# Will this change to a Trainium2 kernel pass its check?

The kernel runs 3 model parts in a row (beit, qwen317, starcoder3) on the 8 cores of one Trainium2 chip. It is written with Tile and Bass and kept as a source tree under src/, which a build step joins into one file. The check builds it, runs it in the instruction-level simulator with the race detector on, and compares the outputs with a reference. The source before the change passes.

## The change

~~~diff
--- a/src/beit/load.py
+++ b/src/beit/load.py
@@ -2,7 +2,7 @@
 from src.beit.config import ORDER, SLOT, TILES
 from src.common.consts import VECS, column
 from src.common.kit import ADD, MUL
-WQKV, BV, TOEP, WO, WUP, FILL, WDOWN, END = 2, 8, 9, 10, 12, 13, 17, 18
+WQKV, BV, TOEP, WO, WUP, FILL, WDOWN, END = 2, 8, 9, 10, 12, 13, 20, 22
 X = (0, 1, 5, 6, 7)
 SEMS = ("b_pre", "b_ga", "b_own")
 OWN = 7 * 16
@@ -27,7 +27,8 @@
     for dst, src in out:
         k.nc.sync.dma_start(out=dst, in_=src).then_inc(k.sem["b_own"], 16)
 def down_load(k):
-    return [(k.sb("b_wdown")[:], rows(k, "beit_w_down"), MIXED)]
+    down = rows(k, "beit_w_down")
+    return [(k.sb("b_wdown")[:, m : m + 2, :], down[:, m : m + 2, :], MIXED) for m in (0, 2)]
 def by_eight(w):
     return w.rearrange("(p j) c -> p j c", j=8)
 def gains(k, engine):
--- a/src/beit/mlp.py
+++ b/src/beit/mlp.py
@@ -33,7 +33,8 @@
     g = int(a >= EARLY)
     t = a - GROUPS[g][0]
     if a == 0:
-        stream.landed(k, nc, load.WDOWN)
+        for n in (0, 1):
+            stream.landed(k, nc, load.WDOWN + n)
         nc.wait_ge(s["o_d"], RESIDUAL + 2 * TILES)
     for n in halves:
         beit, qwen = (("d_ed", "x_ed"), ("d_ea", "x_ea"))[n]
--- a/src/common/mlp.py
+++ b/src/common/mlp.py
@@ -37,7 +37,8 @@
     def part(c, m0, m1):
         for m in range(m0, m1):
             if c == 0 and a == 0:
-                stream.landed(k, nc, M.down_load + m)
+                for p in range(M.down_loads):
+                    stream.landed(k, nc, M.down_load + M.down_loads * m + p)
             bank = FIRST_BANK if c == 0 else 4 + c % 4
             mm = nc.matmul(k.bank(bank), k.sb("m_hid")[:, a, m, :], columns(k.sb(M.down)[:, m, :], M, c), start=m == 0, stop=m == 5)
         if m1 == 6:
--- a/src/common/stream.py
+++ b/src/common/stream.py
@@ -1,16 +1,21 @@
 from src.common.sems import RING
 RUN = 1024
+DEPTH = 3
 def names():
     return [f"ring{n}" for n in range(RING)]
-def issue(k, loads, first, first_short=1 << 30):
+def issue(k, loads, first, beside=False):
     sp = k.nc.sync
     for n, (out, src, credit) in enumerate(loads, first):
-        if n >= RING:
-            sp.wait_ge(k.sem[f"ring{n % RING}"], 16 * (n // RING))
-        long = n >= first_short and len(src.shape) == 2 and src.shape[1] > RUN
+        before = n - (DEPTH if beside else RING)
+        if before >= 0:
+            landed(k, sp, before)
+        long = beside and len(src.shape) == 2 and src.shape[1] > RUN
         for name, count in credit or ():
             sp.wait_ge(k.sem[name], count)
         sp.dma_start(out=out, in_=src, max_dma_last_dim=RUN if long else None).then_inc(k.sem[f"ring{n % RING}"], 16)
 def landed(k, engine, n):
     engine.wait_ge(k.sem[f"ring{n % RING}"], 16 * (n // RING + 1))
+def all_landed(k, engine, n):
+    for m in range(n - RING + 1, n + 1):
+        landed(k, engine, m)
 
--- a/src/qwen/load.py
+++ b/src/qwen/load.py
@@ -2,25 +2,27 @@
 from src.common.kit import MUL
 WQ = FILL
 WKV = WQ + 1
-WO = BEIT_END + 1
-WDOWN = WO + 3
-GATE_UP = (WKV + 2, BEIT_END, WO + 1, WO + 2)
+UP = BEIT_END + 4
+WO = UP + 8
+WDOWN = WO + 2
 END = WDOWN + 6
 SEMS = ("q_small_in", "q_gain")
 def projection(k, name, lo, n, credits):
     return k.sb("q_wqkv")[:, :, lo : lo + n], rows(k, f"qwen317_w_{name}"), credits
-def gate_up(k, n, half, credits):
-    at = slice(half * 8, half * 8 + 8)
+def gate_up(k, n, pair, credits):
+    at = slice(pair * 2, pair * 2 + 2)
     return k.sb("q_wgu")[:, at, n, :], rows(k, f"qwen317_w_{('gate', 'up')[n]}")[:, at, :], credits
 def first_loads(k):
-    out = [projection(k, "q", 0, 256, None), projection(k, "k", 256, 128, None), projection(k, "v", 384, 128, None), gate_up(k, 0, 0, None)]
+    out = [projection(k, "q", 0, 256, None), projection(k, "k", 256, 128, None), projection(k, "v", 384, 128, None)]
+    out += [gate_up(k, 0, t, None) for t in range(4)]
     assert len(out) == BEIT_WDOWN - FILL
     return out
 def loads(k):
-    normed, handed, added, joined = (("h_in1", 16),), (("y_in1", 16), ("ss_in1", 16)), (("o_in0", 16),), (("h2_in0", 16),)
-    out = [gate_up(k, 0, 1, MIXED), (k.sb("q_wo")[:], rows(k, "qwen317_w_o"), normed), gate_up(k, 1, 0, handed), gate_up(k, 1, 1, handed)]
+    handed, added, joined = (("y_in0", 16),), (("o_in0", 16),), (("h2_in0", 16),)
+    out = [gate_up(k, 0, t, MIXED) for t in range(4, 8)] + [gate_up(k, 1, t, handed) for t in range(8)]
+    out += [(k.sb("q_wo")[:, g, :], rows(k, "qwen317_w_o")[:, g, :], handed) for g in range(2)]
     down = rows(k, "qwen317_w_down")
-    out += [(k.sb("q_wdown")[:, m, :], down[:, m, :], (handed, added, joined)[m // 2]) for m in range(6)]
+    out += [(k.sb("q_wdown")[:, m, :], down[:, m, :], added if m < 2 else joined) for m in range(6)]
     assert len(out) == END - BEIT_END
     return out
 def small_sp(k):
--- a/src/qwen/mlp.py
+++ b/src/qwen/mlp.py
@@ -6,13 +6,12 @@
 from src.qwen.config import FT
 class M:
     arrived, gathered, input, tiles, order = "h2_in", "q_h2_all", "q_hx", FT, 0
-    down, down_load, part, recv = "q_wdown", load.WDOWN, "q_part", "q_recv"
+    down, down_load, down_loads, part, recv = "q_wdown", load.WDOWN, 1, "q_part", "q_recv"
     unit, half, first, chunks, blocks, sent = 0, 0, 0, 4, None, 32
 def up_pe(k, u, at=None):
     nc, s, a, c = k.nc.tensor, k.sem, u // CHUNKS, u % CHUNKS
     if u == 0:
-        for n in load.GATE_UP:
-            stream.landed(k, nc, n)
+        stream.all_landed(k, nc, load.WO - 1)
         nc.wait_ge(s["root"], ROOT_QMLP + 1)
     if u >= 2:
         nc.wait_ge(s["m_h"], u - 1)
--- a/src/qwen/oproj.py
+++ b/src/qwen/oproj.py
@@ -9,7 +9,8 @@
 def pe(k, a, c0=0, c1=4):
     nc, s = k.nc.tensor, k.sem
     if a == 0 and c0 == 0:
-        stream.landed(k, nc, load.WO)
+        for n in (0, 1):
+            stream.landed(k, nc, load.WO + n)
     nc.wait_ge(s["q_me"], a + 1)
     if a:
         nc.wait_ge(s["x_ed"], 2)
--- a/src/sections/first.py
+++ b/src/sections/first.py
@@ -148,6 +148,6 @@
     stream.issue(k, q_load.first_loads(k), b_load.FILL)
     q_load.small_sp(k)
     consts.loads(k, k.nc.sync, 2)
-    stream.issue(k, b_load.down_load(k), b_load.WDOWN)
-    stream.issue(k, q_load.loads(k), b_load.END, b_load.END)
+    stream.issue(k, b_load.down_load(k), b_load.WDOWN, True)
+    stream.issue(k, q_load.loads(k), b_load.END, True)
 
--- a/src/sections/second.py
+++ b/src/sections/second.py
@@ -22,7 +22,8 @@
     s_mlp.up_pe(k, 0)
     s_norm.rows_pe(k, 0)
     s_mlp.up_pe(k, 1, {12: lambda: mlp.turn_pe(k, S, 0)})
-    s_mlp.up_pe(k, 2, {4: lambda: s_norm.sum_pe(k, 1), 12: lambda: mlp.turn_pe(k, S, 1), 20: lambda: s_norm.total_pe(k, 1)})
+    s_mlp.up_pe(k, 2, {8: lambda: mlp.turn_pe(k, S, 1), 12: lambda: s_norm.sum_pe(k, 1)})
+    s_norm.total_pe(k, 1)
     mlp.down_pe(k, S, 0)
     s_norm.rows_pe(k, 1)
 def act(k):
@@ -101,7 +102,7 @@
     s_mlp.bias_pool(k, 1)
 def sp(k):
     sp = k.nc.sync
-    stream.issue(k, s_load.loads(k), s_load.WUP, s_load.WUP)
+    stream.issue(k, s_load.loads(k), s_load.WUP, True)
     for name, count in (("m_ed", 7), ("m_ea", 7), ("f_p", 6)):
         sp.wait_ge(k.sem[name], count)
     sp.nop().then_inc(k.sem["end2"], 1)
--- a/src/star/load.py
+++ b/src/star/load.py
@@ -2,24 +2,25 @@
 from src.common.mlp import CHUNKS
 from src.qwen.load import END as QWEN_END
 WUP = QWEN_END
-GROUP = 4
-BUP = WUP + 6
+GROUP, PARTS = 2, 3
+BUP = WUP + 12
 BDOWN = BUP + 1
 WDOWN = BDOWN + 1
-END = WDOWN + 2 * CHUNKS
+END = WDOWN + 2 * CHUNKS * PARTS
 def loads(k):
     out, up = [], rows(k, "starcoder3_w_up")
-    summed, normed, added = (("o_in1", 16), ("x_o", 8), ("p_sent", 32)), (("h2_in1", 16),), (("p_in0", 16),)
-    for n in range(6):
+    for n in range(12):
         at = slice(n * GROUP, (n + 1) * GROUP)
-        out.append((k.sb("s_wup")[:, at, :], up[:, at, :], (summed, summed, normed, normed, normed, added)[n]))
+        out.append((k.sb("s_wup")[:, at, :], up[:, at, :], (("o_in1", 16), ("x_o", 8), ("p_sent", 32))))
     out.append((k.sb("s_bup")[0:1, :], k.ins["starcoder3_b_up"][:].unsqueeze(0), (("m_o", 8),)))
     bias = k.ins["starcoder3_b_down"][:].rearrange("(j c) -> j c", j=8)
     out.append((k.sb("s_bd")[:], bias.unsqueeze(0).to_broadcast([16, 8, 384]), None))
     down = rows(k, "starcoder3_w_down")
-    windows = added, added, (("h3_in0", 16),), (("p_in1", 16),), (("m_u", 6),), None
+    windows = (("p_in0", 16),), (("h3_in0", 16),), (("m_u", 6),)
     for m in range(2 * CHUNKS):
-        out.append((k.sb("s_wdown")[:, m, :], down[:, m, :], windows[m]))
+        for n in range(PARTS):
+            at = slice(n * 1024, (n + 1) * 1024)
+            out.append((k.sb("s_wdown")[:, m, at], down[:, m, at], windows[m // 2]))
     assert len(out) == END - WUP
     return out
 
--- a/src/star/mlp.py
+++ b/src/star/mlp.py
@@ -14,7 +14,7 @@
     return min(n, 1), slice(lo * CHUNK_X, hi * CHUNK_X), BANK[n]
 class M:
     arrived, gathered, input, tiles, order = "h3_in", "s_h_all", "s_hx", FT, 8
-    down, down_load, part, recv = "s_wdown", load.WDOWN, "s_part", "s_recv"
+    down, down_load, down_loads, part, recv = "s_wdown", load.WDOWN, load.PARTS, "s_part", "s_recv"
     unit, half, first, chunks, blocks, sent = 6, 2, 8, 6, BLOCKS, 64
     before = 4
 def order_dve(k, a):
~~~

## Review

The diff moves the turn_pe, sum_pe and total_pe calls in src/sections/second.py and renumbers ring loads. Starting from that hunk, what orders do the engines follow in the second section?

~~~text
$ cat -n src/sections/second.py | sed -n '1,80p'
1	from src.beit import tail as b_tail
2	from src.common import exchange, mlp, stream
3	from src.common.counts import TABLE
4	from src.qwen import mlp as q_mlp
5	from src.qwen import oproj as q_oproj
6	from src.star import load as s_load
7	from src.star import mlp as s_mlp
8	from src.star import norm as s_norm
9	Q, S = q_mlp.M, s_mlp.M
10	def pe(k):
11	    q_mlp.up_pe(k, 0)
12	    q_oproj.sum_pe(k, 1)
13	    b_tail.late_pe(k)
14	    q_mlp.up_pe(k, 1, {8: lambda: mlp.turn_pe(k, Q, 0), 12: lambda: q_oproj.square_pe(k, 1)})
15	    q_mlp.up_pe(k, 2, {4: lambda: b_tail.rows_pe(k), 8: lambda: mlp.turn_pe(k, Q, 1)})
16	    k.nc.tensor.wait_ge(k.sem["t_a"], 5)
17	    mlp.down_pe(k, Q, 0)
18	    q_mlp.up_pe(k, 3)
19	    q_mlp.up_pe(k, 4, {8: lambda: mlp.turn_pe(k, Q, 3)})
20	    q_mlp.up_pe(k, 5, {0: lambda: s_norm.sum_pe(k, 0), 8: lambda: mlp.turn_pe(k, Q, 4), 12: lambda: s_norm.total_pe(k, 0)})
21	    mlp.down_pe(k, Q, 1)
22	    s_mlp.up_pe(k, 0)
23	    s_norm.rows_pe(k, 0)
24	    s_mlp.up_pe(k, 1, {12: lambda: mlp.turn_pe(k, S, 0)})
25	    s_mlp.up_pe(k, 2, {4: lambda: s_norm.sum_pe(k, 1), 12: lambda: mlp.turn_pe(k, S, 1), 20: lambda: s_norm.total_pe(k, 1)})
26	    mlp.down_pe(k, S, 0)
27	    s_norm.rows_pe(k, 1)
28	def act(k):
29	    k.warm("Silu", 3)
30	    q_mlp.up_act(k, 0)
31	    k.table(TABLE)
32	    q_oproj.rows_act(k, 1)
33	    k.warm("Silu", 6)
34	    q_mlp.up_act(k, 1)
35	    b_tail.rows_act(k)
36	    q_mlp.up_act(k, 2)
37	    mlp.down_act(k, Q, 0)
38	    q_mlp.up_act(k, 3)
39	    q_mlp.up_act(k, 4)
40	    s_norm.out_act(k, 0)
41	    k.table(TABLE)
42	    s_norm.root_act(k, 0)
43	    k.warm("Silu", 7)
44	    q_mlp.up_act(k, 5)
45	    mlp.down_act(k, Q, 1)
46	    k.warm("Gelu_apprx_tanh", 4)
47	    s_mlp.up_act(k, 0)
48	    s_norm.rows_act(k, 0)
49	    s_mlp.up_act(k, 1)
50	    s_norm.out_act(k, 1)
51	    k.table(TABLE)
52	    s_norm.root_act(k, 1)
53	    k.warm("Gelu_apprx_tanh", 5)
54	    s_mlp.up_act(k, 2)
55	    mlp.down_act(k, S, 0)
56	    s_norm.rows_act(k, 1)
57	def dve(k):
58	    mlp.order_dve(k, Q, 0)
59	    q_mlp.up_dve(k, 0)
60	    q_oproj.rows_dve(k, 1)
61	    mlp.turn_dve(k, Q, 0)
62	    b_tail.late_dve(k)
63	    q_oproj.norm_dve(k, 1)
64	    for u in (1, 2):
65	        q_mlp.up_dve(k, u)
66	        mlp.turn_dve(k, Q, u)
67	    mlp.down_dve(k, Q, 0)
68	    mlp.order_dve(k, Q, 1)
69	    q_mlp.up_dve(k, 3)
70	    mlp.turn_dve(k, Q, 3)
71	    q_mlp.up_dve(k, 4)
72	    s_norm.out_dve(k, 0)
73	    mlp.turn_dve(k, Q, 4)
74	    s_norm.moments_dve(k, 0)
75	    s_norm.norm_dve(k, 0)
76	    q_mlp.up_dve(k, 5)
77	    mlp.turn_dve(k, Q, 5)
78	    mlp.down_dve(k, Q, 1)
79	    s_mlp.order_dve(k, 0)
80	    s_norm.order_dve(k, 0)
~~~

The PE now runs turn_pe(S, 1) at step 8 and s_norm.sum_pe(1) at step 12 of s_mlp.up_pe(2), and total_pe(1) after it; ACT runs out_act(1) and root_act(1) ahead of s_mlp.up_act(2). What do the step keys in src/star/mlp.py mean, which banks and semaphores does up_pe use, and does a PE wait now lie behind that ACT order?

~~~text
$ cat -n src/star/mlp.py | sed -n '1,80p'
1	from src.common import exchange, stream
2	from src.common.consts import column
3	from src.common.kit import ACT, ADD, MUL
4	from src.common.mlp import CHUNK, CHUNKS, ordered
5	from src.star import load
6	from src.star.config import FT, WRAP
7	SEMS = ("z_b", "z_p", "z_y")
8	REMOTE = ("y2_in0", "y2_in1", "y2_in2", "y2_in3")
9	BLOCKS, CHUNK_X = 8, 64
10	PIECES = ((0, 6), (0, 3), (3, 5), (5, 6))
11	BANK = (3, 3, 0, 1)
12	def piece(n):
13	    lo, hi = PIECES[n]
14	    return min(n, 1), slice(lo * CHUNK_X, hi * CHUNK_X), BANK[n]
15	class M:
16	    arrived, gathered, input, tiles, order = "h3_in", "s_h_all", "s_hx", FT, 8
17	    down, down_load, part, recv = "s_wdown", load.WDOWN, "s_part", "s_recv"
18	    unit, half, first, chunks, blocks, sent = 6, 2, 8, 6, BLOCKS, 64
19	    before = 4
20	def order_dve(k, a):
21	    nc, s = k.nc.vector, k.sem
22	    nc.wait_ge(s[f"{M.arrived}{a}"], exchange.LANDED)
23	    if a:
24	        nc.wait_ge(s["p_sent"], M.sent)
25	    for j in range(FT):
26	        out = k.sb(f"{M.input}{a}")[:, j, :].rearrange("p (r q) -> p r q", q=16)
27	        src = k.sb(f"{M.gathered}{a}")[:, :, j % WRAP * 16 : j % WRAP * 16 + 16]
28	        op = nc.tensor_scalar(out, src, column(k, "starcoder3_g_m", j), column(k, "starcoder3_b_m", j), MUL, ADD)
29	        if j % 4 == 3:
30	            op.then_inc(s["m_o"], 1)
31	def up_pe(k, u, at=None):
32	    nc, s, a, c, n = k.nc.tensor, k.sem, u // CHUNKS, u % CHUNKS, M.unit + u
33	    if u == 0:
34	        stream.landed(k, nc, load.BUP)
35	    nc.wait_ge(s["m_h"], n - 1)
36	    ps = k.bank(n % 2)[:, 0:CHUNK]
37	    nc.matmul(ps, k.sb("ones")[0:1, :], k.sb("s_bup")[0:1, c * CHUNK : (c + 1) * CHUNK], start=True, stop=False)
38	    for j in range(FT):
39	        ordered(k, M, a, j)
40	        if u == 0 and j % load.GROUP == 0:
41	            stream.landed(k, nc, load.WUP + j // load.GROUP)
42	        if at and j in at:
43	            at[j]()
44	        mm = nc.matmul(ps, k.sb(f"s_hx{a}")[:, j, :], k.sb("s_wup")[:, j, c * CHUNK : (c + 1) * CHUNK], start=False, stop=j == FT - 1)
45	    mm.then_inc(s["m_u"], 1)
46	def up_act(k, u):
47	    nc, s, n = k.nc.scalar, k.sem, M.unit + u
48	    nc.wait_ge(s["m_u"], n + 1)
49	    nc.wait_ge(s["m_t"], n - 1)
50	    nc.activation(k.sb("m_tok")[:, n % 2, :], k.bank(n % 2)[:, 0:CHUNK], ACT.Gelu_apprx_tanh).then_inc(s["m_h"], 1)
51	def bias_pool(k, a):
52	    nc, s = k.nc.gpsimd, k.sem
53	    stream.landed(k, nc, load.BDOWN)
54	    nc.wait_ge(s["f_rows"], 2 * a + 2)
55	    nc.tensor_tensor(k.sb("s_res")[:, a, :], k.sb("s_xr")[:, a, :], k.sb("s_bd")[:], ADD).then_inc(s["z_b"], 1)
56	def sum_pe(k, n):
57	    nc, s, (a, cols, bank), (lo, hi) = k.nc.tensor, k.sem, piece(n), PIECES[n]
58	    recv = k.sb("s_recv")[:, a, lo * 512 : hi * 512].rearrange("p (c j x) -> p j c x", j=BLOCKS, x=CHUNK_X)
59	    nc.wait_ge(s[f"p_in{2 + n}"], exchange.LANDED)
60	    if n < 2:
61	        nc.wait_ge(*((s["z_y"], 1) if n else (s["f_rows"], 4)))
62	    for j in range(BLOCKS):
63	        mm = nc.matmul(k.bank(bank)[:, 0 : (hi - lo) * CHUNK_X], k.sb("spread")[:, 7 - j : 135 - j], recv[:, j], start=j == 0, stop=j == BLOCKS - 1)
64	    mm.then_inc(s["z_p"], 1)
65	def rows_dve(k, n):
66	    nc, s, (a, cols, bank) = k.nc.vector, k.sem, piece(n)
67	    nc.wait_ge(s["z_b"], a + 1)
68	    nc.wait_ge(s["z_p"], n + 1)
69	    nc.tensor_tensor(k.sb("s_y2")[:, a, cols], k.bank(bank)[:, 0 : cols.stop - cols.start], k.sb("s_res")[:, a, cols], ADD).then_inc(s["z_y"], 1)
70	def rows_pool(k, n):
71	    a, cols, _ = piece(n)
72	    k.nc.gpsimd.wait_ge(k.sem["z_y"], n + 1)
73	    exchange.to_first(k, [(lambda rank: k.sb(f"y2_sb{n}")[:, rank, :], k.sb("s_y2")[:, a, cols])], f"y2_in{n}")
~~~

The calls mlp.turn_pe and mlp.down_pe in src/sections/second.py, lines 24 to 26, point to src/common/mlp.py, which the diff also changes. Which waits, banks and increments do these functions hold?

~~~text
$ cat -n src/common/mlp.py | sed -n '1,80p'
1	from src.common import exchange, stream
2	from src.common.kit import ACT, BF
3	CHUNKS, CHUNK = 3, 256
4	SEMS = ("m_o", "m_u", "m_s", "m_h", "m_t", "m_e", "m_d", "m_ed", "m_ea", "p_sent")
5	REMOTE = ("p_in0", "p_in1", "p_in2", "p_in3", "p_in4", "p_in5")
6	ROWS = [("m_hid", (128, 2, 6, 128), BF), ("m_silu", (128, 2, CHUNK), BF)]
7	FIRST_BANK = 2
8	def order_dve(k, M, a):
9	    nc, s = k.nc.vector, k.sem
10	    nc.wait_ge(s[f"{M.arrived}{a}"], exchange.LANDED)
11	    if not a:
12	        nc.wait_ge(s["d_sent"], 5 * exchange.SENT)
13	    for g in range(M.tiles // 4):
14	        out = k.sb(f"{M.input}{a}")[:, 4 * g : 4 * g + 4, :].rearrange("p j (r q) -> p r j q", q=16)
15	        src = k.sb(f"{M.gathered}{a}")[:, :, 64 * g : 64 * g + 64].rearrange("p r (j q) -> p r j q", q=16)
16	        nc.tensor_copy(out, src).then_inc(s["m_o"], 1)
17	def ordered(k, M, a, j):
18	    if j % 4 == 0:
19	        k.nc.tensor.wait_ge(k.sem["m_o"], M.order + M.tiles // 4 * a + j // 4 + 1)
20	def turn_pe(k, M, u):
21	    nc, s, n, a = k.nc.tensor, k.sem, M.unit + u, u // CHUNKS
22	    nc.wait_ge(s["m_h"], n + 1)
23	    nc.wait_ge(s["m_e"], n)
24	    if u % CHUNKS == 0:
25	        nc.wait_ge(s["m_ed"], (M.first + M.chunks * a) // 2)
26	    for m in range(2):
27	        t = nc.transpose(k.bank_bf(4)[:, m * 128 : (m + 1) * 128], k.sb("m_tok")[:, n % 2, m * 128 : (m + 1) * 128], k.sb("ident")[:])
28	    t.then_inc(s["m_t"], 1)
29	def turn_dve(k, M, u):
30	    nc, s, n, a, c = k.nc.vector, k.sem, M.unit + u, u // CHUNKS, u % CHUNKS
31	    nc.wait_ge(s["m_t"], n + 1)
32	    if c == 0 and M.half:
33	        nc.wait_ge(s["m_d"], M.before * (a + 1))
34	    nc.tensor_copy(k.sb("m_hid")[:, a, 2 * c : 2 * c + 2, :], k.bank_bf(4)[:, 0:CHUNK].rearrange("p (m t) -> p m t", m=2)).then_inc(s["m_e"], 1)
35	def down_pe(k, M, a, after=None):
36	    nc, s, n = k.nc.tensor, k.sem, M.first + M.chunks * a
37	    def part(c, m0, m1):
38	        for m in range(m0, m1):
39	            if c == 0 and a == 0:
40	                stream.landed(k, nc, M.down_load + m)
41	            bank = FIRST_BANK if c == 0 else 4 + c % 4
42	            mm = nc.matmul(k.bank(bank), k.sb("m_hid")[:, a, m, :], columns(k.sb(M.down)[:, m, :], M, c), start=m == 0, stop=m == 5)
43	        if m1 == 6:
44	            mm.then_inc(s["m_d"], 1)
45	            if after and c in after:
46	                after[c]()
47	    if n:
48	        nc.wait_ge(s["m_ed"], n // 2)
49	        nc.wait_ge(s["m_ea"], n // 2)
50	    nc.wait_ge(s["m_e"], M.unit + CHUNKS * a + 2)
51	    for c in (0, 1):
52	        part(c, 0, 4)
53	    turn_pe(k, M, CHUNKS * a + 2)
54	    nc.wait_ge(s["m_e"], M.unit + CHUNKS * (a + 1))
55	    for c in (0, 1):
56	        part(c, 4, 6)
57	    for c in range(2, M.chunks):
58	        if c >= 4:
59	            nc.wait_ge(s["m_ea" if c % 2 else "m_ed"], (n + c - 4) // 2 + 1)
60	        part(c, 0, 6)
61	def columns(w, M, c):
62	    return w.rearrange("p (j c x) -> p c j x", j=M.blocks, x=512 // M.blocks)[:, c] if M.blocks else w[:, c * 512 : (c + 1) * 512]
63	def down_dve(k, M, a):
64	    empty(k, k.nc.vector, M, a, 0)
65	def down_act(k, M, a):
66	    empty(k, k.nc.scalar, M, a, 1)
67	def empty(k, engine, M, a, odd):
68	    s = k.sem
69	    if M.sent:
70	        engine.wait_ge(s["p_sent"], M.sent)
71	    for c in range(odd, M.chunks, 2):
72	        engine.wait_ge(s["m_d"], M.first + M.chunks * a + c + 1)
73	        out, ps = k.sb(M.part)[:, a, c * 512 : (c + 1) * 512], k.bank(4 + c % 4 if c else FIRST_BANK)
74	        if odd:
75	            engine.activation(out, ps, ACT.Copy).then_inc(s["m_ea"], 1)
76	        else:
77	            engine.tensor_copy(out, ps).then_inc(s["m_ed"], 1)
78	def down_pool_pieces(k, M, a, pieces):
79	    nc, s, n = k.nc.gpsimd, k.sem, M.first + M.chunks * a
80	    for lo, hi, landed in pieces:
~~~

Step keys are values of j inside up_pe, which runs them mid-accumulation; units alternate banks 0 and 1, turn_pe uses bank 4, down_pe starts on bank 2 and bank 5, and turn_pe waits on m_h, m_e and m_ed. This leaves s_norm open. Which banks and waits do sum_pe, total_pe, out_act and root_act in src/star/norm.py have?

~~~text
$ cat -n src/star/norm.py | sed -n '1,80p'
1	from src.common import exchange, rows
2	from src.common.counts import ROOT_STAR, STAT_STAR
3	from src.common.kit import ACT, ADD, FREE, MAX, MUL, SUB
4	from src.star.config import WRAP
5	SEMS = ("f_p", "f_d", "f_sq", "f_x", "f_rows")
6	REMOTE = ("h3_in0", "h3_in1", "y1_in")
7	ROWS, RES = 256, 384
8	def sum_pe(k, a):
9	    nc, s = k.nc.tensor, k.sem
10	    nc.wait_ge(s[f"p_in{a}"], exchange.LANDED)
11	    nc.wait_ge(*((s["f_rows"], 2) if a else (s["root"], ROOT_STAR)))
12	    rows.add_up(k, k.bank(3), k.sb("q_recv")[:, a, :], WRAP).then_inc(s["f_p"], 1)
13	def out_dve(k, a):
14	    nc, s, y1 = k.nc.vector, k.sem, k.sb("q_y1T")[:, a, 0:256]
15	    nc.wait_ge(s["f_p"], 3 * a + 1)
16	    nc.tensor_tensor(y1, k.bank(3)[:, 0:256], k.sb("q_x1T")[:, a, :], ADD).then_inc(s["f_d"], 1)
17	    nc.wait_ge(s["f_d"], 7 * a + 1)
18	    tok = k.sb("r_tok")[:, a, :].rearrange("p (h s q) -> p s h q", h=2, q=16)
19	    halves = y1.rearrange("p (h n q) -> p h q n", h=2, q=16)
20	    nc.tensor_reduce(tok[:, 0, :, :], halves, axis=FREE, op=ADD)
21	    nc.wait_ge(s["f_sq"], a + 1)
22	    nc.tensor_reduce(tok[:, 1, :, :], k.sb("r_sq")[:, a, :].rearrange("p (h q n) -> p h q n", h=2, q=16), axis=FREE, op=ADD).then_inc(s["stat"], 1)
23	def out_act(k, a):
24	    nc, s = k.nc.scalar, k.sem
25	    nc.wait_ge(s["f_d"], 7 * a + 1)
26	    out = k.sb("r_sq")[:, a, :].rearrange("p (h q n) -> p h n q", h=2, q=16)
27	    nc.activation(out, k.sb("q_y1T")[:, a, 0:256].rearrange("p (h n q) -> p h n q", h=2, q=16), ACT.Square).then_inc(s["f_sq"], 1)
28	def order_dve(k, a):
29	    nc, s, y1 = k.nc.vector, k.sem, k.sb("q_y1T")[:, a, :]
30	    nc.tensor_copy(y1[:, 256:384], y1[:, 0:128]).then_inc(s["f_x"], 1)
31	    if a:
32	        nc.wait_ge(s["f_rows"], 2)
33	    nc.tensor_copy(k.sb("s_xa")[:].rearrange("p (t q j) -> p t j q", t=2, q=16), y1[:, 0:256].rearrange("p (j t q) -> p t j q", t=2, q=16))
34	    nc.wait_ge(s["f_x"], 2 * a + 1)
35	    nc.tensor_copy(k.sb("s_xb")[:].rearrange("p (t q j) -> p t j q", t=3, q=16), y1.rearrange("p (j t q) -> p t j q", t=3, q=16)).then_inc(s["f_x"], 1)
36	def rows_pe(k, a):
37	    nc, s, ps = k.nc.tensor, k.sem, k.bank_bf(3)
38	    nc.wait_ge(s["f_x"], 2 * a + 2)
39	    for n in range(5):
40	        src = k.sb("s_xa")[:, n * 128 : (n + 1) * 128] if n < 2 else k.sb("s_xb")[:, (n - 2) * 128 : (n - 1) * 128]
41	        t = nc.transpose(ps[:, n * 128 : (n + 1) * 128], src, k.sb("ident")[:])
42	    t.then_inc(s["f_p"], 1)
43	def total_pe(k, a):
44	    nc, s, tok = k.nc.tensor, k.sem, k.sb("r_tok")[:, a, :]
45	    nc.wait_ge(s["stat"], STAT_STAR + a + 1)
46	    nc.matmul(k.bank(3)[:, 256:288], k.sb("mean2")[:].to_broadcast([128, 128]), tok[:, 0:32], start=True, stop=False)
47	    nc.matmul(k.bank(3)[:, 256:288], k.sb("mean1")[:].to_broadcast([128, 128]), tok[:, 32:64], start=False, stop=True).then_inc(s["f_p"], 1)
48	def rows_act(k, a):
49	    nc, s = k.nc.scalar, k.sem
50	    nc.wait_ge(s["f_p"], 3 * a + 3)
51	    nc.activation(k.sb("q_y1")[:, a, :], k.bank_bf(3)[:, 0:ROWS], ACT.Copy).then_inc(s["f_rows"], 1)
52	    nc.activation(k.sb("s_xr")[:, a, :], k.bank_bf(3)[:, ROWS : ROWS + RES], ACT.Copy).then_inc(s["f_rows"], 1)
53	def rows_pool(k, a):
54	    k.nc.gpsimd.wait_ge(k.sem["f_rows"], 2 * a + 1)
55	    def place(rank):
56	        return k.y1_all[a * 128 + 16 * rank : a * 128 + 16 * rank + 16, :].rearrange("q (j c) -> (q j) c", j=8)
57	    exchange.to_first(k, [(place, k.sb("q_y1")[:, a, :])], "y1_in")
58	def moments_dve(k, a):
59	    nc, s, ps = k.nc.vector, k.sem, k.bank(3)
60	    mean, sq, var = (k.sb("s_mom")[:, a, n * 16 : (n + 1) * 16] for n in range(3))
61	    nc.wait_ge(s["f_p"], 3 * a + 2)
62	    nc.tensor_copy(mean, ps[:, 256:272]).then_inc(s["f_d"], 1)
63	    nc.wait_ge(s["f_d"], 7 * a + 2)
64	    nc.tensor_tensor(sq, mean, mean, MUL).then_inc(s["f_d"], 1)
65	    nc.wait_ge(s["f_d"], 7 * a + 3)
66	    nc.tensor_tensor(var, ps[:, 272:288], sq, SUB).then_inc(s["f_d"], 1)
67	    nc.wait_ge(s["f_d"], 7 * a + 4)
68	    nc.tensor_scalar(var, var, 0.0, 0.0, MAX, ADD).then_inc(s["f_d"], 1)
69	def root_act(k, a):
70	    nc, s = k.nc.scalar, k.sem
71	    nc.wait_ge(s["f_d"], 7 * a + 5)
72	    rows.inverse_root(k, k.sb("r_rs")[:, a, :], k.sb("s_mom")[:, a, 32:48], ROOT_STAR + a - 5, k.sb("eps5")[:])
73	def norm_dve(k, a):
74	    nc, s, rs, y1 = k.nc.vector, k.sem, k.sb("r_rs")[:, a, :], k.sb("q_y1T")[:, a, 0:256]
75	    t, h = k.sb("s_t")[:, a, :], k.sb("s_h")[:, a, :]
76	    nc.tensor_tensor(rows.tiles(t), rows.tiles(y1), rows.each_tile(k.sb("s_mom")[:, a, 0:16], WRAP), SUB).then_inc(s["f_d"], 1)
77	    nc.wait_ge(s["root"], ROOT_STAR + a + 1)
78	    nc.wait_ge(s["f_d"], 7 * a + 6)
79	    nc.tensor_tensor(rows.tiles(h), rows.tiles(t), rows.each_tile(rs, WRAP), MUL).then_inc(s["f_d"], 1)
80	def norm_pool(k, a):
~~~

The second section printed DVE only down to line 80, so the DVE order beside the moved PE calls is still open. In which order do DVE, Pool and SP of src/sections/second.py run the turn, norm and load steps?

~~~text
$ cat -n src/sections/second.py | sed -n '78,112p'
78	    mlp.down_dve(k, Q, 1)
79	    s_mlp.order_dve(k, 0)
80	    s_norm.order_dve(k, 0)
81	    mlp.turn_dve(k, S, 0)
82	    s_norm.out_dve(k, 1)
83	    mlp.turn_dve(k, S, 1)
84	    s_norm.moments_dve(k, 1)
85	    s_norm.norm_dve(k, 1)
86	    mlp.turn_dve(k, S, 2)
87	    mlp.down_dve(k, S, 0)
88	    s_norm.order_dve(k, 1)
89	    s_mlp.order_dve(k, 1)
90	def pool(k):
91	    q_oproj.norm_pool(k, 1)
92	    b_tail.rows_pool(k)
93	    mlp.down_pool(k, Q, 0)
94	    s_norm.norm_pool(k, 0)
95	    mlp.down_pool(k, Q, 1)
96	    s_norm.rows_pool(k, 0)
97	    s_mlp.bias_pool(k, 0)
98	    s_norm.norm_pool(k, 1)
99	    mlp.down_pool(k, S, 0)
100	    s_norm.rows_pool(k, 1)
101	    s_mlp.bias_pool(k, 1)
102	def sp(k):
103	    sp = k.nc.sync
104	    stream.issue(k, s_load.loads(k), s_load.WUP, s_load.WUP)
105	    for name, count in (("m_ed", 7), ("m_ea", 7), ("f_p", 6)):
106	        sp.wait_ge(k.sem[name], count)
107	    sp.nop().then_inc(k.sem["end2"], 1)
108	    exchange.first_waits(k, sp, {"y0_in": 5, "y1_in": 2})
109	    sp.nop().then_inc(k.sem["end2"], 1)
~~~

On the printed lines the PE order has no cycle: turn_pe(S, 1) needs turn_dve(S, 0), ahead of out_dve(1), total_pe(1) precedes down_pe, which holds turn_pe(S, 2). Open are memory windows of the re-credited loads, and in issue whether waiting for load n-3 also proves load n-RING landed. What is RING, and where are the s_wup, s_wdown, q_wgu, q_wo, q_wdown and b_wdown tiles placed?

~~~text
$ grep -rnE 'RING\b|"(s_wup|s_wdown|q_wgu|q_wo|q_wdown|b_wdown|q_wqkv|s_bup|s_bd)"|def sb\b' src
src/qwen/mlp.py:9:    down, down_load, part, recv = "q_wdown", load.WDOWN, "q_part", "q_recv"
src/qwen/mlp.py:23:        mm = nc.matmul(k.bank(u % 2), k.sb(f"q_hx{a}")[:, j, :], k.sb("q_wgu")[:, j, :, c * CHUNK : (c + 1) * CHUNK], start=j == 0, stop=j == FT - 1)
src/qwen/plan.py:6:    weights, end = stack(W2, ("q_wqkv", (128, 16, 512), BF), ("q_wo", (128, 2, 2048), BF), ("q_wgu", (128, 16, 2, 768), BF), ("q_wdown", (128, 6, 2048), BF))
src/qwen/load.py:11:    return k.sb("q_wqkv")[:, :, lo : lo + n], rows(k, f"qwen317_w_{name}"), credits
src/qwen/load.py:14:    return k.sb("q_wgu")[:, at, n, :], rows(k, f"qwen317_w_{('gate', 'up')[n]}")[:, at, :], credits
src/qwen/load.py:21:    out = [gate_up(k, 0, 1, MIXED), (k.sb("q_wo")[:], rows(k, "qwen317_w_o"), normed), gate_up(k, 1, 0, handed), gate_up(k, 1, 1, handed)]
src/qwen/load.py:23:    out += [(k.sb("q_wdown")[:, m, :], down[:, m, :], (handed, added, joined)[m // 2]) for m in range(6)]
src/qwen/qkv.py:23:        mm = nc.matmul(k.bank(a), k.sb(f"q_hT{a}")[:, j, :], k.sb("q_wqkv")[:, j, :], start=j == 0, stop=j == FT - 1)
src/qwen/oproj.py:23:            mm = nc.matmul(k.bank(4 + c), k.sb("q_mixT")[:, a, g, :], k.sb("q_wo")[:, g, c * 512 : (c + 1) * 512], start=g == 0, stop=g == 1)
src/sections/third.py:5:USED = ("spread", "ident", "ones", "m_hid", "m_tok", "s_hx1", "s_bup", "s_wup", "s_wdown", "s_part", "s_recv", "s_res", *FIRST_USED)
src/common/kit.py:13:    def sb(self, name):
src/common/stream.py:1:from src.common.sems import RING
src/common/stream.py:4:    return [f"ring{n}" for n in range(RING)]
src/common/stream.py:8:        if n >= RING:
src/common/stream.py:9:            sp.wait_ge(k.sem[f"ring{n % RING}"], 16 * (n // RING))
src/common/stream.py:13:        sp.dma_start(out=out, in_=src, max_dma_last_dim=RUN if long else None).then_inc(k.sem[f"ring{n % RING}"], 16)
src/common/stream.py:15:    engine.wait_ge(k.sem[f"ring{n % RING}"], 16 * (n // RING + 1))
src/common/sems.py:1:RING = 6
src/beit/mlp.py:47:            mm = nc.matmul(k.bank(PAIR[a] + n), k.sb(f"b_hidT{g}")[:, m, t * 128 : (t + 1) * 128], k.sb("b_wdown")[:, m, n * 512 : (n + 1) * 512], start=m == 0, stop=m == MT - 1)
src/beit/plan.py:6:                       ("b_wup", (128, 8, 512), BF), ("b_wdown", (128, 4, 1024), BF))
src/beit/load.py:30:    return [(k.sb("b_wdown")[:], rows(k, "beit_w_down"), MIXED)]
src/star/mlp.py:17:    down, down_load, part, recv = "s_wdown", load.WDOWN, "s_part", "s_recv"
src/star/mlp.py:37:    nc.matmul(ps, k.sb("ones")[0:1, :], k.sb("s_bup")[0:1, c * CHUNK : (c + 1) * CHUNK], start=True, stop=False)
src/star/mlp.py:44:        mm = nc.matmul(ps, k.sb(f"s_hx{a}")[:, j, :], k.sb("s_wup")[:, j, c * CHUNK : (c + 1) * CHUNK], start=False, stop=j == FT - 1)
src/star/mlp.py:55:    nc.tensor_tensor(k.sb("s_res")[:, a, :], k.sb("s_xr")[:, a, :], k.sb("s_bd")[:], ADD).then_inc(s["z_b"], 1)
src/star/plan.py:6:    up, end = stack(W1, ("s_wup", (128, 24, 768), BF), ("s_bd", (128, 384), BF), ("s_res", (128, 2, 384), F32),
src/star/plan.py:9:    down, end = stack(W2, ("s_wdown", (128, 6, 3072), BF), ("s_y2", (128, 2, 384), BF))
src/star/plan.py:13:    small, end = stack(ACTS + 58_880, ("s_bup", (1, 768), BF), ("s_t", (128, 2, 256), F32))
src/star/load.py:15:        out.append((k.sb("s_wup")[:, at, :], up[:, at, :], (summed, summed, normed, normed, normed, added)[n]))
src/star/load.py:16:    out.append((k.sb("s_bup")[0:1, :], k.ins["starcoder3_b_up"][:].unsqueeze(0), (("m_o", 8),)))
src/star/load.py:18:    out.append((k.sb("s_bd")[:], bias.unsqueeze(0).to_broadcast([16, 8, 384]), None))
src/star/load.py:22:        out.append((k.sb("s_wdown")[:, m, :], down[:, m, :], windows[m]))
~~~

RING is 6, and src/qwen/plan.py line 6 and src/star/plan.py lines 6 and 9 stack tiles from W1 and W2. With DEPTH 3, load 20 shares ring2 with load 14 yet waits for landed(17), and 21 and 22 meet loads 15 and 16 likewise; issuing 17 waited for load 11. Who defines MIXED, and which engines wait on landed loads, so that 14, 15 and 16 might be proven landed?

~~~text
$ grep -rnE 'MIXED\b|landed\(|stream\.issue|\bload\.W[A-Z]+|"b_own"' src
src/qwen/mlp.py:9:    down, down_load, part, recv = "q_wdown", load.WDOWN, "q_part", "q_recv"
src/qwen/mlp.py:15:            stream.landed(k, nc, n)
src/qwen/load.py:1:from src.beit.load import END as BEIT_END, FILL, MIXED, WDOWN as BEIT_WDOWN, rows
src/qwen/load.py:21:    out = [gate_up(k, 0, 1, MIXED), (k.sb("q_wo")[:], rows(k, "qwen317_w_o"), normed), gate_up(k, 1, 0, handed), gate_up(k, 1, 1, handed)]
src/qwen/qkv.py:19:            for n in (load.WQ, load.WKV, load.WKV + 1):
src/qwen/qkv.py:20:                stream.landed(k, nc, n)
src/qwen/oproj.py:12:        stream.landed(k, nc, load.WO)
src/sections/first.py:146:    stream.issue(k, b_load.first_loads(k), 0)
src/sections/first.py:148:    stream.issue(k, q_load.first_loads(k), b_load.FILL)
src/sections/first.py:151:    stream.issue(k, b_load.down_load(k), b_load.WDOWN)
src/sections/first.py:152:    stream.issue(k, q_load.loads(k), b_load.END, b_load.END)
src/sections/second.py:104:    stream.issue(k, s_load.loads(k), s_load.WUP, s_load.WUP)
src/common/stream.py:14:def landed(k, engine, n):
src/common/mlp.py:40:                stream.landed(k, nc, M.down_load + m)
src/beit/mlp.py:14:        stream.landed(k, nc, load.WUP)
src/beit/mlp.py:36:        stream.landed(k, nc, load.WDOWN)
src/beit/attn.py:16:    stream.landed(k, nc, load.TOEP)
src/beit/fold.py:10:        stream.landed(k, engine, load.WQKV + m)
src/beit/fold.py:51:    stream.landed(k, nc, load.BV)
src/beit/load.py:7:SEMS = ("b_pre", "b_ga", "b_own")
src/beit/load.py:9:MIXED = (("a_in", 80),)
src/beit/load.py:28:        k.nc.sync.dma_start(out=dst, in_=src).then_inc(k.sem["b_own"], 16)
src/beit/load.py:30:    return [(k.sb("b_wdown")[:], rows(k, "beit_w_down"), MIXED)]
src/beit/ln1.py:12:            stream.landed(k, nc, load.X[i])
src/beit/oproj.py:22:                stream.landed(k, nc, load.WO + j // HALF)
src/beit/oproj.py:36:    nc.wait_ge(k.sem["b_own"], load.OWN)
src/star/mlp.py:17:    down, down_load, part, recv = "s_wdown", load.WDOWN, "s_part", "s_recv"
src/star/mlp.py:34:        stream.landed(k, nc, load.BUP)
src/star/mlp.py:41:            stream.landed(k, nc, load.WUP + j // load.GROUP)
src/star/mlp.py:53:    stream.landed(k, nc, load.BDOWN)
~~~

The credits of the streamed loads changed, so what earlier tenants of their bytes exist decides the memory hazards. Which base offsets and stacks do the plan files give for tiles at W1, W2 and neighbours?

~~~text
$ grep -rnE 'stack\(|\bW1\b|\bW2\b|ACTS\b|\(128, .*(BF|F32)\)|place\(' src
src/qwen/plan.py:4:from src.common.layout import ACTS, TAIL, W1, W2
src/qwen/plan.py:6:    weights, end = stack(W2, ("q_wqkv", (128, 16, 512), BF), ("q_wo", (128, 2, 2048), BF), ("q_wgu", (128, 16, 2, 768), BF), ("q_wdown", (128, 6, 2048), BF))
src/qwen/plan.py:7:    assert end == ACTS
src/qwen/plan.py:8:    early, end = stack(TAIL, ("q_ss", (16, 2), F32), ("q_ss_all", (128, 2), F32), ("q_cs", (128, 2, 2, 64), BF), ("q_gn", (128, 2, 128), BF))
src/qwen/plan.py:9:    attn, end = stack(W1, ("q_hT0", (128, 16, 128), BF), ("q_hT1", (128, 16, 128), BF), ("q_rope", (128, 2, 3, 2, 64), F32),
src/qwen/plan.py:10:                      ("q_qk", (128, 2, 3, 128), BF), ("q_qkT", (128, 2, 3, 128), BF), ("q_junk", (128, 3, 128), BF), ("q_v", (128, 2, 128), BF), ("q_p", (128, 2, 2, 256), BF),
src/qwen/plan.py:11:                      ("q_pT", (128, 2, 4, 128), BF), ("q_small", (128, 64), F32))
src/qwen/plan.py:12:    assert end <= W1 + 27_136
src/qwen/plan.py:13:    attn2, _ = stack(W1, ("q_opart", (128, 2, 2048), BF))
src/qwen/plan.py:14:    attn3, end = stack(ACTS + 45_568, ("b_hg", (128, 2, 256), BF), ("q_mixT", (128, 2, 2, 128), BF))
src/qwen/plan.py:15:    attn4, end = stack(ACTS + 49_152, ("q_tab", (128, 2, 2, 3, 2, 64), F32))
src/qwen/plan.py:16:    rows, _ = stack(W2 + 73_728, ("vec_rows2", (128, 128), BF), ("q_gnrow", (1, 256), BF))
src/qwen/plan.py:17:    wide = [row for name in ("q_h_all", "q_h2_all") for row in stack(ACTS, (f"{name}0", (128, 8, 256), BF))[0] + stack(ACTS + 33_792, (f"{name}1", (128, 8, 256), BF))[0]]
src/qwen/plan.py:18:    recv, _ = stack(ACTS + 4_096, ("q_recv_o", (128, 2, 2048), BF))
src/qwen/plan.py:19:    recv2, _ = stack(ACTS + 4_096, ("q_recv", (128, 2, 2048), BF))
src/qwen/plan.py:20:    inputs = stack(ACTS + 20_480, ("q_hx0", (128, 16, 128), BF))[0] + stack(ACTS + 26_624, ("q_hx1", (128, 16, 128), BF))[0]
src/qwen/plan.py:21:    tok, _ = stack(TAIL + 64, ("m_tok", (128, 2, 256), BF))
src/qwen/plan.py:22:    part, _ = stack(ACTS + 12_288, ("q_part", (128, 2, 2048), BF))
src/qwen/plan.py:23:    acts, end = stack(ACTS + 40_960, ("q_x1T", (128, 2, 256), F32), ("q_h2T", (128, 2, 256), BF), ("q_y1T", (128, 2, 384), BF), ("q_y1", (128, 2, 256), BF),
src/qwen/plan.py:24:                      *mlp.ROWS, ("r_sq", (128, 2, 256), F32), ("r_g", (128, 2, 256), F32), ("r_tok", (128, 2, 64), F32), ("r_rs", (128, 2, 16), F32),
src/qwen/plan.py:25:                      ("s_mom", (128, 2, 48), F32), ("s_h", (128, 2, 256), BF))
src/qwen/plan.py:26:    assert end <= ACTS + 58_880, end - ACTS
src/main.py:12:from src.common.layout import CONSTS, W1
src/main.py:43:        rows, end = arena.stack(CONSTS, *consts.rows())
src/main.py:44:        assert end <= W1, end
src/main.py:46:            plan.place(part)
src/common/arena.py:12:    def place(self, plan):
src/common/arena.py:17:def stack(offset, *rows):
src/common/mlp.py:6:ROWS = [("m_hid", (128, 2, 6, 128), BF), ("m_silu", (128, 2, CHUNK), BF)]
src/common/consts.py:14:    return [("ident", (128, 128), BF), ("flip", (128, 128), BF), ("pick", (128, 16), BF), ("spread", (128, 136), BF), ("ident32", (128, 128), F32), ("ones", (128, 128), BF),
src/common/consts.py:15:            *((f"vecs{p}", (128, w), F32) for p, w in enumerate(WIDTH)),
src/common/consts.py:16:            ("mask", (128, 128), BF), ("warm", (128, 8), F32), ("ones32", (128, 1), F32), ("mean1", (128, 1), F32), ("mean2", (128, 1), F32), ("eps6", (128, 1), F32), ("eps5", (128, 1), F32)]
src/common/layout.py:2:W1 = 3_328
src/common/layout.py:3:W2 = W1 + 43_520
src/common/layout.py:4:ACTS = W2 + 98_304
src/common/layout.py:5:TAIL = ACTS + 66_176
src/beit/tail.py:73:    def place(a):
src/beit/tail.py:77:    exchange.to_first(k, [(place(a), k.sb("b_y0")[:, a, :]) for a in range(TILES)], "y0_in")
src/beit/plan.py:3:from src.common.layout import ACTS, TAIL, W1
src/beit/plan.py:5:    weights, _ = stack(W1, ("b_toep", (128, 2, 1152), BF), ("b_wqkv", (128, 3, 8, 128), BF), ("b_wo", (128, 8, 1024), BF),
(85 lines in all)
~~~

MIXED is a_in at 80; q_wqkv loads 14 and 15 are waited for in src/qwen/qkv.py line 20. s_wup covers W1 to W1+36864, with q_opart inside. Open hazards: issue of 20 to 22 before 14 to 16 landed, and widened windows. In src/sections/first.py, does PE run qwen qkv before the beit attention that feeds a_in?

~~~text
$ cat -n src/sections/first.py | sed -n '14,64p'
14	def pe(k):
15	    k.nc.tensor.wait_ge(k.sem["c_pool"], 4)
16	    clock.spin(k, 3, 6)
17	    consts.pe(k, 0)
18	    clock.spin(k, 2, 3)
19	    b_ln1.pe(k)
20	    b_attn.pe(k)
21	    consts.pe(k, 1)
22	    b_oproj.pe(k)
23	    consts.pe(k, 2)
24	    q_load.gains_pe(k)
25	    b_mlp.up_pe(k, 0)
26	    b_mlp.down_pe(k, 0)
27	    b_mlp.down_pe(k, 1)
28	    b_mlp.up_pe(k, 1, {1: lambda: b_tail.reduce_pe(k, 0), 2: lambda: b_tail.square_pe(k, 0), 3: lambda: b_tail.reduce_pe(k, 1)})
29	    b_tail.square_pe(k, 1)
30	    b_mlp.down_pe(k, 2)
31	    q_qkv.pe(k, 0, 0, 16)
32	    q_qkv.pe(k, 1, 0, 4)
33	    q_attn.turn_pe(k, 0)
34	    q_qkv.pe(k, 1, 4, 6)
35	    q_attn.scores_pe(k, 0)
36	    q_qkv.pe(k, 1, 6, 14)
37	    q_attn.weights_pe(k, 0)
38	    q_qkv.pe(k, 1, 14, 15)
39	    q_attn.mix_pe(k, 0)
40	    q_qkv.pe(k, 1, 15, 16)
41	    q_oproj.pe(k, 0)
42	    b_mlp.down_pe(k, 3)
43	    q_attn.turn_pe(k, 1)
44	    q_attn.scores_pe(k, 1)
45	    q_oproj.sum_pe(k, 0)
46	    b_mlp.down_pe(k, 4, (0,))
47	    q_oproj.square_pe(k, 0)
48	    b_mlp.down_pe(k, 4, (1,))
49	    q_attn.weights_pe(k, 1)
50	    q_attn.mix_pe(k, 1)
51	    q_oproj.pe(k, 1)
52	    k.nc.tensor.wait_ge(k.sem["x_ea"], 4)
53	    clock.spin(k, 7, 3)
54	def act(k):
55	    b_load.gains(k, k.nc.scalar)
56	    consts.loads(k, k.nc.scalar, 0)
57	    consts.loads(k, k.nc.scalar, 1, 0, 3)
58	    b_ln1.act(k)
59	    b_attn.act(k)
60	    b_oproj.act(k)
61	    b_mlp.up_act(k, 0)
62	    b_mlp.down_act(k, 0)
63	    b_mlp.down_act(k, 1)
64	    b_mlp.up_act(k, 1, 0, 2)
~~~

q_qkv.pe follows the beit attention and output projection on PE (lines 20 to 31), so a_in at 80 does not itself prove loads 14 and 15 landed; SP lines were not shown. The remaining proof for load 14 could be queue order, with landed(17) seen first. How do the docs treat completion order of DMAs issued on one engine queue?

~~~text
$ grep -rnE '([Ff][Ii][Ff][Oo]|same (queue|ring|engine)|in order|out of order|semaphore race|complete[sd]? (in|out)|happens.before).*' docs
(library or docs, not printed)
~~~

docs/trainium-docs/engines/05-dma-engines.md, around lines 423 to 427 and 520, says that a DMA which reads bytes written by an earlier DMA has to be issued after a wait on the earlier one's completion semaphore, since a shared queue does not order the two. Whether landed(17) proves 14 is left open here. The next question is whether SP, between the loads and down_load in src/sections/first.py, waits for anything that proves 14, 15 and 16. What do lines 138 to 152 hold?

~~~text
$ cat -n src/sections/first.py | sed -n '138,152p'
138	    b_mlp.down_pool(k, 2)
139	    q_oproj.empty_pool(k, 0)
140	    k.nc.gpsimd.wait_ge(k.sem["o_in0"], 16)
141	    b_mlp.down_pool(k, 3)
142	    q_oproj.norm_pool(k, 0)
143	    b_mlp.down_pool(k, 4)
144	    q_oproj.empty_pool(k, 1)
145	def sp(k):
146	    stream.issue(k, b_load.first_loads(k), 0)
147	    b_load.own_sp(k, k.nc.sync.partition_id())
148	    stream.issue(k, q_load.first_loads(k), b_load.FILL)
149	    q_load.small_sp(k)
150	    consts.loads(k, k.nc.sync, 2)
151	    stream.issue(k, b_load.down_load(k), b_load.WDOWN)
152	    stream.issue(k, q_load.loads(k), b_load.END, b_load.END)
~~~

The other open point is how the race detector judges a wait that two unordered DMA increments on one semaphore can meet, which would decide the ring2 case only if landed(17) does not prove load 14. Which stub lines under lib/concourse speak of it?

~~~text
$ grep -rnE '([Rr]ace.{0,80}(semaphore|sem)|(semaphore|sem).{0,80}[Rr]ace|[Uu]nordered.{0,60}(inc|DMA)|monoton)' lib/concourse
(library or docs, not printed)
~~~

Lines 145 to 152 show no wait written between first_loads and down_load, except what small_sp and consts.loads may hold, unread. The lib grep did not show how the detector judges two unordered increments. The order of PE, ACT and DVE is closed on printed lines; the ring hand-over at loads 20 to 22 and the widened memory windows stay open. Does the check pass?

## Verdict

1. The change splits loads, limits loads beside compute to depth 3, alters credits, and moves the star norm calls on PE.
2. Order: turn_pe(S, 1) needs m_h 8 (up_act(1)) and m_e 7 (turn_dve(S, 0), ahead of out_dve(1)). out_act(1) follows up_act(1). root_act(1) precedes up_act(2), and needs moments_dve(1), which needs total_pe(1). That stands before down_pe, whose turn_pe(S, 2) needs m_h 9. No cycle. f_p keeps its order 4, 5, 6; bank 3 is guarded by f_rows 2.
3. Star memory: s_wdown parts 4 and 5 reach 36864 bytes, over q_wgu from 24576, and wait m_u 6, all Qwen up units. Parts 2 and 3 wait h3_in0. s_wup covers q_opart; p_sent 32 likely ends its sends. Other tenants before h2_in1 or p_in0 were not read: open. The q_wo window, h_in1 to y_in0, is also open.
4. Ring: RING is 6, so depth 3 proves load n-6 by the chain from load 23 on. Loads 20 to 22 wait for 17 to 19, while 14 to 16 were not waited for by the printed SP lines. This semaphore race risk is the heaviest and stays open; the detector's rule was not seen. It is weighed as likely not flagged, with low confidence.
5. The closed order and guards favour passing.

Forecast: passes.

## The check

~~~text
tile_stack_beit_qwen317_starcoder3.py: 37 modules, 1799 lines
Relative error of output 0 in the simulator: 3.366e-03
Relative error of output 1 in the simulator: 4.792e-03
Relative error of output 2 in the simulator: 5.425e-03
1 passed
~~~

## What the pass rests on

The check passed, with errors of 3.366e-03, 4.792e-03 and 5.425e-03, so none of the risks left open fired in this run. The printed lines show the changed PE order resting on total_pe(k, 1) standing ahead of down_pe(k, S, 0). Does the kernel stop when these two calls are exchanged?

total_pe(k, 1) must precede down_pe(k, S, 0) on PE, because down_pe calls turn_pe(S, 2), which waits for m_h 9. That count comes from up_act(2), behind root_act(1) on ACT, which waits for f_d 12. moments_dve(1) gives that count after f_p 5, which total_pe(1) increments. With the calls exchanged, PE waits for ACT, ACT for DVE and DVE for PE, so the kernel should deadlock.

~~~diff
--- a/src/sections/second.py
+++ b/src/sections/second.py
@@ -23,8 +23,8 @@
     s_norm.rows_pe(k, 0)
     s_mlp.up_pe(k, 1, {12: lambda: mlp.turn_pe(k, S, 0)})
     s_mlp.up_pe(k, 2, {8: lambda: mlp.turn_pe(k, S, 1), 12: lambda: s_norm.sum_pe(k, 1)})
+    mlp.down_pe(k, S, 0)
     s_norm.total_pe(k, 1)
-    mlp.down_pe(k, S, 0)
     s_norm.rows_pe(k, 1)
 def act(k):
     k.warm("Silu", 3)
~~~

Deadlock is likely: PE should stop on m_h at 9 in turn_pe(S, 2), ACT on f_d at 12 in root_act(1), and DVE on f_p at 5 in moments_dve(1), likely on each core.

~~~text
tile_stack_beit_qwen317_starcoder3.py: 37 modules, 1799 lines
E   concourse.bass_interp.DeadlockException: Deadlock detected!
Core 1 deadlocked waiting for Sem202 (f_d), sem=8 is_ge 14 in I-3981
Core 1 deadlocked waiting for Sem198 (m_ed), sem=4 is_ge 7 in I-475
Core 1 deadlocked waiting for Sem201 (f_p), sem=4 is_ge 5 in I-2801
Core 1 deadlocked waiting for Sem202 (f_d), sem=8 is_ge 12 in I-2346
Core 1 deadlocked waiting for Sem194 (m_h), sem=8 is_ge 9 in I-2027
(cores stuck: [0, 1, 2, 3, 4, 5, 6, 7]; every core's waits and its program are in check.log)
1 failed
~~~

## Why

In src/sections/second.py the changed PE order calls s_norm.total_pe(k, 1) before mlp.down_pe(k, S, 0). total_pe(1) raises f_p to 5 for moments_dve(1), whose increments bring f_d to 12 for root_act(1). up_act(2) follows on ACT and raises m_h to 9, for which turn_pe(S, 2) waits inside down_pe. With the two calls exchanged, all eight cores stuck; core 1 showed waits for m_h 9, f_d 12 and f_p 5. The runs bear out this order, but do not isolate why the ring depth at loads 20 to 22 or the changed load credits caused no failure. In these runs, the kernel held with total_pe(1) ahead of down_pe(S, 0), and deadlocked when down_pe came first with its wait on a count that depended on total_pe.

Read before the verdict: src/sections/second.py:1-80, src/star/mlp.py:1-80, src/common/mlp.py:1-80, src/star/norm.py:1-80, src/sections/second.py:78-112, src/sections/first.py:14-64, src/sections/first.py:138-152.
